# Will this change to a Trainium2 kernel pass its check?

The kernel runs 3 model parts in a row (loftr, wavlm, wan) on the 8 cores of one Trainium2 chip. It is written with Tile and Bass and kept as a source tree under src/, which a build step joins into one file. The check builds it, runs it in the instruction-level simulator with the race detector on, and compares the outputs with a reference. The source before the change passes.

## The change

~~~diff
--- a/src/loftr/front.py
+++ b/src/loftr/front.py
@@ -16,7 +16,7 @@
     s.at["percore"] = s.load(k["percore"][:, :], ins["percore"][bass.ds(me * 128, 128), :], k["percore"])
     for name in ("k", "v", "q"):
         s.tiles(("l", name), t["l_w" + name], ins["loftr_w_" + name])
-        if name == "q":
+        if name == "k":
             s.at["table"] = s.load(k["table"][:, :], ins["table"][:, 128:], k["table"])
     for lane, vectors in ((s.rows, (("g_a", 0), ("b_a", 6))), (s.small, (("g_m", 12), ("b_m", 18)))):
         for name, row in vectors:
--- a/src/schedule.py
+++ b/src/schedule.py
@@ -74,9 +74,6 @@
     wan.spread(h, k, n)
     wan.fold(h, n, range(0, 3))
     wan.keep_warm(h, k, 14)
-    x.after(w["w_xg1"][:, :, :, :])
-    x.gather((n["n_kv2g"][:, :, :, :, :].rearrange("p r t a c -> p r (t a c)"), flat3(n["n_kvs2"][:, :, :, :].rearrange("p t a c -> p t (a c)"))),
-             stream="quiet")
     with s.block(h, "stream_mod", gate=w["w_xg1"]):
         wan_loads.mod_columns(h, s, n, ins, 1)
     wavlm.feed_forward(h, k, w)
@@ -92,10 +89,7 @@
     x.gather((flat(n["n_ng"]), flat3(n["n_wn"])))
     wan.modulation(h, k, n, 1)
     x.gather((n["n_modg1"][:, :].rearrange("p (r c) -> p r c", r=8), n["n_msend1"][:, :]))
-    wan.normal_keys(h, k, n)
-    x.settle("quiet")
-    wan.turn_keys(h, k, n)
-    wan.keep_warm(h, k, 4)
+    wan.keep_warm(h, k, 8)
     with s.block(h, "stream_cq1", gate=n["n_ng"]):
         wan_loads.square(s, n, ins, "cq", range(1, 3))
         wan_loads.square(s, n, ins, "o", range(0, 2))
@@ -107,6 +101,9 @@
         wan_loads.square(s, n, ins, "o", range(2, 4))
     wan.self_attention(h, k, n)
     x.scatter((flat(n["n_recv"]), flat(n["n_send"])))
+    x.gather((n["n_kv2g"][:, :, :, :, :].rearrange("p r t a c -> p r (t a c)"), flat3(n["n_kvs2"][:, :, :, :].rearrange("p t a c -> p t (a c)"))),
+             stream="quiet")
+    x.settle("quiet")
     wan.keep_warm(h, k, 14)
     wan.spread_rest(h, n)
     wan.zeros(h, n)
--- a/src/wan/crosskv.py
+++ b/src/wan/crosskv.py
@@ -47,10 +47,11 @@
     dve.wait(act, norms.rsqrt(h, t["n_r2"][:, :], t["n_r2"][:, :], 1.0 / D, EPS))
     for tt in range(2):
         ins = nc.vector.tensor_scalar(_rows(t, tt), _rows(t, tt), t["n_r2"][:, tt : tt + 1], None, ALU.mult)
-    dve.up(ins)
-def turn_keys(h, k, t, banks):
+    return dve.up(ins)
+def turn_keys(h, k, t, banks, normed):
     nc, pe, act, dve = h.nc, h.pe, h.act, h.dve
     vecs = k["vecs2"]
+    pe.wait(dve, normed)
     act.wait(dve, dve.up(nc.vector.tensor_tensor(t["n_gg"][:, :], vecs[:, G_CQ : G_CQ + 12], vecs[:, G_CK : G_CK + 12], ALU.mult)))
     dve.wait(dve, dve.n)
     for b, bank in enumerate(banks):
--- a/src/wan/layer.py
+++ b/src/wan/layer.py
@@ -25,17 +25,6 @@
         h.pe.holds(*_names(t, "mem", "memT"), k["ident"], *h.bank[0:3])
         h.act.holds(t["n_memT"], h.bank[1])
         h.dve.holds(t["n_memT"], h.bank[0], h.bank[2])
-def normal_keys(h, k, t):
-    with h.section("wan_normal_keys"):
-        crosskv.normal_keys(h, k, t)
-        h.act.holds(*_names(t, "kv2g", "junk", "r2"))
-        h.dve.holds(*_names(t, "kv2g", "r2"))
-def turn_keys(h, k, t):
-    with h.section("wan_turn_keys"):
-        crosskv.turn_keys(h, k, t, h.bank[0:3])
-        h.pe.holds(t["n_kv2g"], k["ident"], *h.bank[0:3])
-        h.act.holds(*_names(t, "gg", "k2T"), h.bank[1])
-        h.dve.holds(*_names(t, "gg", "k2T"), k["vecs2"], h.bank[0], h.bank[2])
 def spread(h, k, t):
     with h.section("wan_spread"):
         mod.slot_bias(h, k, t, h.bank[5], mod.spread(h, t, 0))
@@ -94,15 +83,17 @@
 def token_stages(h, k, t, w):
     with h.section("wan_tokens"):
         x2b = tokens.output(h, k, t, w["w_y"][:, :, :])
-        q = tokens.queries(h, k, t, x2b)
-        cmix = tokens.cross(h, k, t, q)
+        normed = crosskv.normal_keys(h, k, t)
+        tokens.queries(h, k, t, x2b)
+        crosskv.turn_keys(h, k, t, [h.bank[i] for i in (3, 4, 2)], normed)
+        cmix = tokens.cross(h, k, t)
         x3b = tokens.cross_output(h, k, t, cmix)
         tokens.second_norm(h, k, t, x3b)
         h.table(GELU)
         h.pe.holds(*_names(t, "mixB", "bias", "x2b", "sq", "q2p", "k2T", "p2", "pT2", "kv2g", "cmix", "wco0", "wco1", "wco2", "wco3", "x3b"))
         h.pe.holds(k["pick64"], k["ones"], k["ident"], *h.bank)
-        h.act.holds(*_names(t, "x2", "x2b", "sq", "rs", "p2", "neg", "tot", "pT2", "cmix", "x3", "x3b", "c", "n", "mods"), *h.bank)
-        h.dve.holds(*_names(t, "mixB", "x2", "mods", "q2p", "rs", "neg", "tot", "p2", "pT2", "cmix", "x3", "c", "n"), w["w_y"], *h.bank)
+        h.act.holds(*_names(t, "x2", "x2b", "sq", "rs", "p2", "neg", "tot", "pT2", "cmix", "x3", "x3b", "c", "n", "mods", "kv2g", "junk", "r2", "gg", "k2T"), *h.bank)
+        h.dve.holds(*_names(t, "mixB", "x2", "mods", "q2p", "rs", "neg", "tot", "p2", "pT2", "cmix", "x3", "c", "n", "kv2g", "gg", "r2", "k2T"), w["w_y"], k["vecs2"], *h.bank)
 def feed_forward(h, k, t):
     with h.section("wan_ffn"):
         bias = k["vecs2"][:, B_UP : B_UP + 5]
--- a/src/wan/plan.py
+++ b/src/wan/plan.py
@@ -70,7 +70,7 @@
     ("n_rs", [128, 64], F32, "AC", 22528),
     ("n_hid", [112, 5, 512], BF16, "WM", 18432),
     ("n_y", [128, 12, 64], BF16, "AC", 0),
-    ("n_zero", [128, 768], BF16, "AC", 33472),
+    ("n_zero", [128, 768], BF16, "AC", 36864),
     ("n_ynat0", [64, 768], BF16, "AC", 3072),
     ("n_ynat1", [64, 768], BF16, "AC", 4608),
     ("n_yall0", [64, 8, 768], BF16, "WM", 0),
--- a/src/wan/tokens.py
+++ b/src/wan/tokens.py
@@ -56,7 +56,6 @@
             kk = 6 * b + i
             ins = nc.tensor.matmul(total, lhsT=k["ones"][:, :], rhs=t["n_sq"][:, kk, :], start=kk == 0, stop=kk == KT - 1)
     act.wait(pe, pe.up(ins))
-    filler(h, k, h.bank[3])(4)
     scale = norms.rsqrt(h, t["n_rs"][:, :], total, 1.0 / D, EPS, factor=math.log(SCALE))
     dve.wait(act, scale)
     rs = t["n_rs"][:, :].unsqueeze(1).unsqueeze(1).to_broadcast([128, 3, 2, N])
@@ -64,10 +63,11 @@
         out = t["n_q2p"][:, 3 * b : 3 * b + 3, 0:4:3, :]
         ins = nc.vector.tensor_tensor(out, bank[:, 0:384].rearrange("p (a e n) -> p a e n", e=2, n=N), rs, ALU.mult)
     return dve.up(ins)
-def cross(h, k, t, q):
+def cross(h, k, t):
     have = []
     nc, pe, act, dve = h.nc, h.pe, h.act, h.dve
-    pe.wait(dve, q)
+    pe.wait(dve, dve.n)
+    pe.wait(act, act.n)
     def score(pair, out):
         for hh in range(2):
             ins = nc.tensor.matmul(
~~~

## Review

The diff moves the quiet gather of n_kv2g behind self-attention, folds key normalisation and turning into the wan_tokens section, and moves n_zero. What order of calls does src/schedule.py have around these places before the change?

~~~text
$ cat -n src/schedule.py | sed -n '40,119p'
40	    wavlm.zeros(h, k, w)
41	    x.scatter((l["l_got"][:, :], l["l_send"][:, :]), pattern=ROWS)
42	    with s.block(h, "stream_loftr_o", gate=l["l_got"]):
43	        loftr_front.later_loads(s, l, ins, ("o",))
44	    loftr.queries(h, k, l)
45	    loftr.prefix(h, k, l)
46	    x.scatter((l["l_pab"][:, :], l["l_pre"][:, :]), pattern=ROWS)
47	    loftr.inside(h, k, l)
48	    wan.mem_columns(h, k, n)
49	    with s.block(h, "stream_wavlm", gate=l["l_pab"], small=[s.late, s.bias]):
50	        loftr_front.later_loads(s, l, ins, ("mup", "mdown"))
51	        wavlm_loads.bias_loads(s.bias, nc.sync, w, ins)
52	        wavlm_loads.loads(s, w, ins, ("k", "v", "q"))
53	        wavlm_loads.small_loads(h, s.late, nc.sync, k, w, ins)
54	        wan_loads.vector_rows(h, s.late, nc.sync, k["rows2"], ins)
55	    loftr.closing(h, k, l, n)
56	    loftr.feed_forward(h, k, l)
57	    wavlm.project(h, s, k, w, l["l_y"], l["l_y"][:, :, 0:NA])
58	    window(x, w)
59	    loftr.rows_out(h, k, l)
60	    wan.keep_warm(h, k, 16)
61	    with s.block(h, "stream_raw", gate=w["w_vn"], small=[s.late]):
62	        wavlm_loads.loads(s, w, ins, ("o",))
63	        wan_loads.mod_columns(h, s, n, ins, 0)
64	        wavlm_loads.ffn_loads(s, w, ins)
65	        wan_loads.slot_columns(h, s, n, ins)
66	        wan_loads.late_small(h, s.late, nc.sync, n, ins)
67	    wavlm.attention(h, k, w)
68	    wavlm.vector_table(h, k, w)
69	    wan.cond(h, k, n)
70	    wan.modulation(h, k, n, 0)
71	    x.gather((n["n_modg0"][:, :].rearrange("p (r c) -> p r c", r=8), n["n_msend0"][:, :]))
72	    wavlm.close_attention(h, k, w, l["l_y"], l["l_y"][:, :, 0:NA])
73	    x.gather(*((flat(w[f"w_xg{c}"]), flat3(w[f"w_nb{c}"])) for c in range(2)))
74	    wan.spread(h, k, n)
75	    wan.fold(h, n, range(0, 3))
76	    wan.keep_warm(h, k, 14)
77	    x.after(w["w_xg1"][:, :, :, :])
78	    x.gather((n["n_kv2g"][:, :, :, :, :].rearrange("p r t a c -> p r (t a c)"), flat3(n["n_kvs2"][:, :, :, :].rearrange("p t a c -> p t (a c)"))),
79	             stream="quiet")
80	    with s.block(h, "stream_mod", gate=w["w_xg1"]):
81	        wan_loads.mod_columns(h, s, n, ins, 1)
82	    wavlm.feed_forward(h, k, w)
83	    x.scatter(*((flat(w[f"w_parts{c}"]), flat(w[f"w_part{c}"])) for c in range(2)))
84	    wan.rope_tables(h, k, n)
85	    wan.fold(h, n, range(3, 6))
86	    wan.keep_warm(h, k, 8)
87	    with s.block(h, "stream_cq3", gate=w["w_parts1"]):
88	        wan_loads.square(s, n, ins, "cq", range(3, 4))
89	        wan_loads.square(s, n, ins, "cq", range(0, 1))
90	    wavlm.finish(h, k, w)
91	    wan.input_norm(h, k, n, w)
92	    x.gather((flat(n["n_ng"]), flat3(n["n_wn"])))
93	    wan.modulation(h, k, n, 1)
94	    x.gather((n["n_modg1"][:, :].rearrange("p (r c) -> p r c", r=8), n["n_msend1"][:, :]))
95	    wan.normal_keys(h, k, n)
96	    x.settle("quiet")
97	    wan.turn_keys(h, k, n)
98	    wan.keep_warm(h, k, 4)
99	    with s.block(h, "stream_cq1", gate=n["n_ng"]):
100	        wan_loads.square(s, n, ins, "cq", range(1, 3))
101	        wan_loads.square(s, n, ins, "o", range(0, 2))
102	    wan.queries_keys(h, k, n)
103	    x.gather((n["n_sg"][:, :], n["n_srow"][:, :]), pattern="R p f -> S (R p) f")
104	    wan.values_rope(h, k, n)
105	    wan.keep_warm(h, k, 6, bank=5)
106	    with s.block(h, "stream_co", gate=n["n_sg"]):
107	        wan_loads.square(s, n, ins, "o", range(2, 4))
108	    wan.self_attention(h, k, n)
109	    x.scatter((flat(n["n_recv"]), flat(n["n_send"])))
110	    wan.keep_warm(h, k, 14)
111	    wan.spread_rest(h, n)
112	    wan.zeros(h, n)
113	    wavlm.rows_out(h, k, w)
114	    with s.block(h, "stream_last", gate=n["n_recv"]):
115	        wan_loads.square(s, n, ins, "co", range(0, 4))
116	    wan.token_stages(h, k, n, w)
117	    with s.block(h, "stream_ffn", small=[s.bias]):
118	        wan_loads.feed_forward(s, n, ins)
119	        for rows in (y0, y1):
~~~

src/schedule.py lines 77-79 and 95-97 hold the old quiet gather, its settle and the two key sections, all ahead of queries_keys at line 102; after the change the gather follows line 109. Hazards so far: n_kv2g, n_kvs2, n_zero and n_k2T sharing bytes with tiles alive later, the queue order, and PSUM banks 2 to 4. Where does src/wan/plan.py place each tile?

~~~text
$ cat -n src/wan/plan.py | sed -n '1,80p'
1	from src.common.arena import BF16, F32
2	ROWS = [
3	    ("n_wmod0", [128, 12, 384], BF16, "W1", 36864),
4	    ("n_wmod1", [128, 12, 768], BF16, "W1", 46080),
5	    *((f"n_wo{q}", [128, 3, 1536], BF16, "W1", 9216 * q) for q in range(4)),
6	    *((f"n_wcq{q}", [128, 3, 1536], BF16, "W1", 36864 + 9216 * q) for q in range(4)),
7	    *((f"n_wco{q}", [128, 3, 1536], BF16, "W2", 9216 * q) for q in range(4)),
8	    ("n_wup", [128, 12, 560], BF16, "W1", 0),
9	    ("n_wdown", [112, 5, 1536], BF16, "W1", 13440),
10	    *((f"n_hg{c}", [128, 8, 3, 64], BF16, "W1", 36864 + 3072 * c) for c in range(4)),
11	    *((f"n_part{c}", [128, 8, 3, 64], BF16, "W1", 49152 + 3072 * c) for c in range(4)),
12	    *((f"n_parts{c}", [128, 8, 3, 64], BF16, "W1", 61440 + 3072 * c) for c in range(4)),
13	    ("n_raw", [128, 12, 3, 256], BF16, "W1", 0),
14	    ("n_wckv", [128, 12, 384], BF16, "WM", 18432),
15	    ("n_wf", [128, 6, 6, 128], BF16, "WF", 0),
16	    ("n_mem", [128, 2, 1536], BF16, "W2", 36864),
17	    ("n_memT", [128, 12, 256], BF16, "W2", 27648),
18	    ("n_junk", [128, 1536], BF16, "AC", 33472),
19	    ("n_junk32", [128, 2, 3, 128], F32, "W2", 30720),
20	    ("n_kvs2", [128, 2, 2, 192], BF16, "WM", 12288),
21	    ("n_kv2g", [128, 8, 2, 2, 192], BF16, "WM", 0),
22	    ("n_k2T", [128, 12, 256], BF16, "WM", 12288),
23	    ("n_modg0", [128, 24], F32, "CK", 15456),
24	    ("n_modg1", [128, 48], F32, "CK", 15552),
25	    ("n_mods", [128, 72], F32, "CK", 15744),
26	    ("n_sc", [128, 12], BF16, "CK", 16032),
27	    ("n_mod0", [128, 12], BF16, "CK", 16064),
28	    ("n_bslot", [128, 8], F32, "CK", 16096),
29	    ("n_btmp", [128, 6], F32, "CK", 16320),
30	    ("n_msend0", [128, 3], F32, "CK", 16160),
31	    ("n_msend1", [128, 6], F32, "CK", 16192),
32	    ("n_gg", [128, 12], F32, "CK", 16224),
33	    ("n_r2", [128, 2], F32, "CK", 16288),
34	    ("n_bias", [12, 4, 128], BF16, "CK", 7264),
35	    ("n_bckv", [1, 384], BF16, "CK", 5152),
36	    ("n_wn", [128, 6, 64], BF16, "AC", 29888),
37	    ("n_ng", [128, 8, 6, 64], BF16, "W2", 18432),
38	    ("n_csn", [128, 12, 64], BF16, "W1", 64512),
39	    ("n_dup", [128, 12, 128], BF16, "W2", 24576),
40	    ("n_cs", [128, 2, 768], BF16, "WM", 24576),
41	    ("n_kq", [128, 1792], BF16, "AC", 0),
42	    ("n_rot", [128, 1792], BF16, "AC", 3584),
43	    ("n_sqr", [128, 2, 512], BF16, "AC", 7168),
44	    ("n_t1", [128, 2, 512], BF16, "AC", 9216),
45	    ("n_t2", [128, 2, 512], BF16, "AC", 33472),
46	    ("n_rk", [128, 512], F32, "AC", 11264),
47	    ("n_p", [128, 3, 512], BF16, "AC", 13312),
48	    ("n_v", [128, 4, 256], BF16, "AC", 16384),
49	    ("n_pT", [128, 4, 768], BF16, "WM", 18432),
50	    ("n_srow", [1, 1024], BF16, "AC", 25280),
51	    ("n_sg", [8, 1024], BF16, "AC", 31424),
52	    ("n_neg", [128, 6], F32, "AC", 23296),
53	    ("n_tot", [128, 6], F32, "AC", 23328),
54	    ("n_rq", [128, 6], F32, "AC", 23360),
55	    ("n_send", [128, 8, 2, 64], BF16, "AC", 18432),
56	    ("n_recv", [128, 8, 2, 64], BF16, "AC", 20480),
57	    ("n_mixB", [128, 4, 64], BF16, "AC", 22784),
58	    ("n_x2", [128, 12, 64], F32, "W2", 36864),
59	    ("n_x2b", [128, 12, 64], BF16, "W2", 39936),
60	    ("n_x3", [128, 12, 64], F32, "W2", 41472),
61	    ("n_x3b", [128, 12, 64], BF16, "W2", 44544),
62	    ("n_q2p", [128, 6, 4, 64], BF16, "AC", 0),
63	    ("n_p2", [128, 6, 256], BF16, "AC", 3072),
64	    ("n_pT2", [128, 12, 128], BF16, "AC", 6144),
65	    ("n_cmix", [128, 12, 64], BF16, "AC", 9216),
66	    ("n_c", [128, 12, 64], F32, "AC", 10752),
67	    ("n_sq", [128, 12, 64], BF16, "AC", 13824),
68	    ("n_n", [128, 12, 64], BF16, "AC", 15360),
69	    *((f"n_h3{c}", [128, 3, 64], BF16, "AC", 16896 + 384 * c) for c in range(4)),
70	    ("n_rs", [128, 64], F32, "AC", 22528),
71	    ("n_hid", [112, 5, 512], BF16, "WM", 18432),
72	    ("n_y", [128, 12, 64], BF16, "AC", 0),
73	    ("n_zero", [128, 768], BF16, "AC", 33472),
74	    ("n_ynat0", [64, 768], BF16, "AC", 3072),
75	    ("n_ynat1", [64, 768], BF16, "AC", 4608),
76	    ("n_yall0", [64, 8, 768], BF16, "WM", 0),
77	    ("n_yall1", [64, 8, 768], BF16, "AC", 6144),
78	]
~~~

src/wan/plan.py puts n_kv2g at WM 0 (8*2*2*192*2 = 12288 bytes), n_kvs2 and n_k2T both at WM 12288, n_junk at AC 33472 (3072 bytes, ending at 36544) and n_zero newly at AC 36864. Which lines in the WavLM plan name WM or AC?

~~~text
$ grep -rnE '"(WM|AC)"' src/wavlm
src/wavlm/plan.py:16:    ("w_kg", [128, 4, 6, 64], BF16, "AC", 12288),
src/wavlm/plan.py:17:    ("w_ks", [128, 6, 64], BF16, "AC", 18432),
src/wavlm/plan.py:18:    ("w_neg", [128, 6], F32, "AC", 19200),
src/wavlm/plan.py:19:    ("w_sum", [128, 6], F32, "AC", 19232),
src/wavlm/plan.py:20:    ("w_x1", [128, 6, 64], F32, "AC", 19456),
src/wavlm/plan.py:21:    ("w_x1b", [128, 6, 64], BF16, "AC", 20992),
src/wavlm/plan.py:22:    ("w_rs", [128, 64], F32, "AC", 21760),
src/wavlm/plan.py:23:    ("w_sq", [128, 6, 64], BF16, "AC", 22016),
src/wavlm/plan.py:24:    ("w_p", [128, 6, 256], BF16, "AC", 25280),
src/wavlm/plan.py:25:    ("w_pT", [128, 12, 128], BF16, "AC", 28352),
src/wavlm/plan.py:26:    ("w_c", [128, 6, 64], F32, "AC", 31424),
src/wavlm/plan.py:27:    ("w_n", [128, 6, 64], F32, "AC", 32960),
src/wavlm/plan.py:28:    *((f"w_nb{c}", [128, 3, 64], BF16, "AC", 34496 + 384 * c) for c in range(2)),
src/wavlm/plan.py:29:    ("w_hid", [128, 3, 512], BF16, "AC", 35264),
src/wavlm/plan.py:33:    ("w_x2", [128, 6, 64], F32, "AC", 25280),
src/wavlm/plan.py:34:    ("w_x2b", [128, 6, 64], BF16, "AC", 26816),
src/wavlm/plan.py:35:    ("w_y", [128, 6, 64], BF16, "AC", 27584),
src/wavlm/plan.py:36:    ("w_ynat", [64, 768], BF16, "AC", 28352),
~~~

w_hid at AC 35264 spans to 35264 + 3*512*2 = 38336, and n_zero at 36864 ends at 36864 + 768*2 = 38400. src/wan/plan.py imports from src/common/arena.py: how large is AC, and how does the arena guard bytes that two tiles share?

~~~text
$ cat -n src/common/arena.py | sed -n '1,60p'
1	from concourse import mybir
2	BF16, F32 = mybir.dt.bfloat16, mybir.dt.float32
3	SIZES = dict(W1=73728, W2=46080, WM=27648, WF=9216, CK=16384, AC=38912)
4	def region_starts():
5	    at, out = 0, {}
6	    for name, size in SIZES.items():
7	        out[name] = at
8	        at += size
9	    return out, at
10	STARTS, TOTAL = region_starts()
11	class Arena:
12	    def __init__(self, nc):
13	        self.nc = nc
14	        self.base = -(-nc.sbuf_base // 32) * 32
15	        self.fence = nc.alloc_sbuf_tensor("arena", [128, TOTAL], mybir.dt.uint8, align_bytes=32)
16	        self.placed = {}
17	    def place(self, name, shape, dtype, region, offset=0):
18	        size = mybir.dt.size(dtype)
19	        for n in shape[1:]:
20	            size *= n
21	        assert offset % 32 == 0 and offset + size <= SIZES[region], (name, offset, size, region)
22	        t = self.nc.alloc_sbuf_tensor_at(name, list(shape), dtype, offset=self.base + STARTS[region] + offset)
23	        self.placed[name] = t
24	        return t
25	    def plan(self, rows):
26	        return {name: self.place(name, shape, dtype, region, offset) for name, shape, dtype, region, offset in rows}
~~~

src/common/arena.py line 3 gives AC 38912 bytes, so n_zero ends inside. Lines 17-24 place each tile at a fixed offset and assert its alignment and that it fits its region, with no check on shared bytes. Where are section and holds, and the gather, settle, after and stream handling defined?

~~~text
$ grep -rnE 'def (section|holds|gather|scatter|settle|after|block|table|filler|keep_warm|window|up|wait|load|tiles|spread_rest|zeros|normal_keys|turn_keys)\b|^class |"table"\]' src
src/wan/tokens.py:8:def tiles(bank, n=N):
src/wan/layer.py:18:def keep_warm(h, k, count, bank=7):
src/wan/layer.py:28:def normal_keys(h, k, t):
src/wan/layer.py:33:def turn_keys(h, k, t):
src/wan/layer.py:44:def spread_rest(h, t):
src/wan/layer.py:89:def zeros(h, t):
src/wan/crosskv.py:42:def normal_keys(h, k, t):
src/wan/crosskv.py:51:def turn_keys(h, k, t, banks):
src/wan/loads.py:8:    def up(dst, src):
src/wavlm/layer.py:19:def zeros(h, k, t):
src/wavlm/exchange.py:1:def window(x, t):
src/wavlm/qkv.py:19:    def up(dst, src):
src/schedule.py:32:    ins["table"] = nc.inline_tensor(consts.table_data(), name="table_in")[:, :]
src/common/warm.py:6:def filler(h, k, bank):
src/common/arena.py:11:class Arena:
src/common/stream.py:4:class Stream:
src/common/stream.py:11:    def block(self, h, name, gate=None, small=()):
src/common/stream.py:18:    def load(self, dst, src, holds, engine=None):
src/common/stream.py:27:    def tiles(self, key, dst, w, ks=None):
src/common/lanes.py:3:class Lane:
src/common/lanes.py:6:    def up(self, ins, by=1):
src/common/lanes.py:13:    def wait(self, lane, count):
src/common/lanes.py:16:    def holds(self, *tensors, at=None):
src/common/lanes.py:18:class Hands:
src/common/lanes.py:34:    def table(self, name):
src/common/lanes.py:37:    def section(self, name, extra=()):
src/common/root.py:1:class Rows:
src/common/consts.py:61:    e, t = h.nc.gpsimd, k["table"]
src/common/ffn.py:4:def up(h, *, x, w, bias, hid, tiles, rows, banks):
src/common/exchange.py:7:class Exchange:
src/common/exchange.py:13:    def settle(self, stream):
src/common/exchange.py:43:    def gather(self, *pairs, pattern=GATHER, stream=None):
src/common/exchange.py:45:    def scatter(self, *pairs, pattern=SCATTER):
src/common/exchange.py:47:    def after(self, arrived):
src/loftr/front.py:15:    s.at["eye"] = s.load(k["eye"][:, :], ins["table"][:, 0:128], k["eye"])
src/loftr/front.py:20:            s.at["table"] = s.load(k["table"][:, :], ins["table"][:, 128:], k["table"])
src/loftr/front.py:65:    def wait(tile, kk):
src/build.py:43:class Module:
src/build.py:158:def load(name):
~~~

The exchange queue is in src/common/exchange.py, the lanes in src/common/lanes.py. What do gather, settle and after do with streams and semaphores?

~~~text
$ cat -n src/common/exchange.py | sed -n '1,60p'
1	from contextlib import ExitStack
2	from src.common.direct import send_all
3	ALL = [list(range(8))]
4	RING = 8
5	STREAMS = 3
6	GATHER, SCATTER, ROWS = "R p f -> S p R f", "R p S f -> S p R f", "R (S p) f -> S (R p) f"
7	class Exchange:
8	    def __init__(self, tc):
9	        self.tc, self.last, self.open, self.taken, self.turn = tc, None, {}, 0, 0
10	    def settle_all(self):
11	        for stream in list(self.open):
12	            self.settle(stream)
13	    def settle(self, stream):
14	        if stream in self.open:
15	            cc, slot, count, sources, _ = self.open.pop(stream)
16	            cc.wait_inc(slot, count, acquire_for_writing=sources, block_collective=True)
17	    def _take(self, slots, stream):
18	        self.settle(stream)
19	        self.taken += slots
20	        for other in [o for o, sends in self.open.items() if self.taken - sends[-1] > RING]:
21	            self.settle(other)
22	    def _sends(self, pairs, stream=None, **how):
23	        tc = self.tc
24	        if stream is None:
25	            stream = self.turn % STREAMS
26	            self.turn += 1
27	        with ExitStack() as stack:
28	            if self.last is not None:
29	                stack.enter_context(tc.issue_after(self.last))
30	            self._take(len(pairs) + 1, stream)
31	            outs = [dst for dst, _ in pairs]
32	            cc = stack.enter_context(tc.collective(replica_groups=ALL, shared_outs=outs, sems=len(pairs) + 1, stream=stream))
33	            *slots, sent = cc.sems
34	            incs = [
35	                cc.remote_dma_broadcast_einops(dst, src, remote_sem=got, local_sem=sent, **how)
36	                for got, (dst, src) in zip(slots, pairs)
37	            ]
38	            for got, inc, (dst, _) in zip(slots, incs, pairs):
39	                cc.wait_inc(got, inc, acquire=[dst])
40	            own = tc.nc.gpsimd.remote_dma_broadcast_local_sem_inc * len(pairs)
41	            self.open[stream] = (cc, sent, own, [src for _, src in pairs], self.taken - len(pairs) - 1)
42	            self.last = cc.last_trigger.ins
43	    def gather(self, *pairs, pattern=GATHER, stream=None):
44	        self._sends(pairs, stream=stream, repeat=pattern)
45	    def scatter(self, *pairs, pattern=SCATTER):
46	        self._sends(pairs, rearrange=pattern)
47	    def after(self, arrived):
48	        pool = self.tc.nc.gpsimd
49	        with self.tc.issue_after(self.last):
50	            gate = pool.keepalive_nop([pool.lower_ap(arrived)])
51	        self.last = gate.ins
52	    def direct(self, outs, parcels, targets, stream):
53	        tc = self.tc
54	        with ExitStack() as stack:
55	            if self.last is not None:
56	                stack.enter_context(tc.issue_after(self.last))
57	            self._take(len(outs) + 1, stream)
58	            cc = stack.enter_context(tc.collective(
59	                replica_groups=ALL, shared_outs=outs, sems=len(outs) + 1, stream=stream, alternate_barrier_sems=True))
60	            send_all(tc, cc, parcels, targets, outs)
~~~

Stream None in exchange.py cycles over 3 numbers while "quiet" stands apart. Line 16 waits for a send through wait_inc naming its sources, here n_kvs2, and the new settle precedes token_stages. The list named src/common/lanes.py as the home of up, wait, holds and section. How are the counts kept and what do holds and section give to Tile?

~~~text
$ cat -n src/common/lanes.py | sed -n '1,75p'
1	from contextlib import contextmanager
2	LN_EXP, GELU = "natural_log_exp_and_others", "gelu_apprx_tanh_and_others"
3	class Lane:
4	    def __init__(self, tc, engine, name):
5	        self.e, self.sem, self.n, self.held = engine, tc.alloc_semaphore(name), 0, []
6	    def up(self, ins, by=1):
7	        ins.then_inc(self.sem, by)
8	        self.n += by
9	        return self.n
10	    def then(self, ins):
11	        self.wait(self, self.up(ins))
12	        return self.n
13	    def wait(self, lane, count):
14	        if count:
15	            self.e.wait_ge(lane.sem, count)
16	    def holds(self, *tensors, at=None):
17	        self.held.append((at, [t[:] for t in tensors]))
18	class Hands:
19	    def __init__(self, tc):
20	        self.tc, self.nc = tc, tc.nc
21	        nc = tc.nc
22	        self.pe, self.act, self.dve, self.pool = (
23	            Lane(tc, e, n) for e, n in ((nc.tensor, "pe"), (nc.scalar, "act"), (nc.vector, "dve"), (nc.gpsimd, "pool"))
24	        )
25	        self.sp = Lane(tc, nc.sync, "sp")
26	        self.lanes = [self.pe, self.act, self.dve, self.pool, self.sp]
27	        self._me = {}
28	        self.bank = [nc.alloc_psum_tensor(f"bank{i}", [128, 512]) for i in range(8)]
29	    def me(self, engine):
30	        key = str(engine.engine)
31	        if key not in self._me:
32	            self._me[key] = engine.partition_id()
33	        return self._me[key]
34	    def table(self, name):
35	        self.nc.scalar.preload_act_table_set(name)
36	    @contextmanager
37	    def section(self, name, extra=()):
38	        done = {}
39	        lanes = [*self.lanes, *extra]
40	        for lane in lanes:
41	            lane.n, lane.held = 0, []
42	        with self.tc.tile_critical(name=name, done=done):
43	            yield
44	            for lane in lanes:
45	                assert lane.n or not lane.held, f"{name}: {lane.sem} holds tensors but never counts"
46	                if lane.n:
47	                    done[(lane.sem, lane.n)] = []
48	                for at, tensors in lane.held:
49	                    done.setdefault((lane.sem, at or lane.n), []).extend(tensors)
~~~

In src/wan/crosskv.py, the diff makes normal_keys return a DVE count that turn_keys has PE wait on. Which engine touches n_kv2g, n_junk, n_r2 and n_k2T, and under which waits?

~~~text
$ cat -n src/wan/crosskv.py | sed -n '1,80p'
1	import math
2	from concourse import mybir
3	from src.common import norms
4	from src.wan.config import D, EPS, G_CK, G_CQ
5	ALU, ACT = mybir.AluOpType, mybir.ActivationFunctionType
6	BF16 = mybir.dt.bfloat16
7	def turn_mem(h, k, t, banks):
8	    nc, pe, act, dve = h.nc, h.pe, h.act, h.dve
9	    for b, bank in enumerate(banks):
10	        view = bank[:, :].bitcast(BF16)
11	        for i in range(4):
12	            for tt in range(2):
13	                at = i * 256 + tt * 128
14	                src = t["n_mem"][:, tt, (b * 4 + i) * 128 : (b * 4 + i) * 128 + 128]
15	                ins = nc.tensor.transpose(view[:, at : at + 128], src, k["ident"][:, :])
16	        turned = pe.up(ins)
17	        lane, copy = (act, nc.scalar.copy) if b % 2 else (dve, nc.vector.tensor_copy)
18	        lane.wait(pe, turned)
19	        have = lane.up(copy(t["n_memT"][:, b * 4 : b * 4 + 4, :], view.rearrange("p (k r) -> p k r", r=256)))
20	        pe.wait(lane, have)
21	def project(h, k, t, banks):
22	    nc, pe = h.nc, h.pe
23	    counts = []
24	    for tt, bank in enumerate(banks):
25	        out = bank[:, 0:384]
26	        nc.tensor.matmul(out, lhsT=k["ones"][0:1, :], rhs=t["n_bckv"][0:1, :], start=True, stop=False)
27	        for kk in range(12):
28	            ins = nc.tensor.matmul(out, lhsT=t["n_memT"][:, kk, tt * 128 : tt * 128 + 128], rhs=t["n_wckv"][:, kk, :], start=False, stop=kk == 11)
29	        counts.append(pe.up(ins))
30	    return counts
31	def store(h, t, banks, counts):
32	    nc, act, dve = h.nc, h.act, h.dve
33	    for tt, bank in enumerate(banks):
34	        lane, copy = (act, nc.scalar.copy) if tt else (dve, nc.vector.tensor_copy)
35	        lane.wait(h.pe, counts[tt])
36	        lane.holds(t["n_kvs2"], at=lane.up(copy(t["n_kvs2"][:, tt, :, :], bank[:, 0:384].rearrange("p (a c) -> p a c", a=2))))
37	def pieces(head):
38	    core, at = divmod(head * 128, 192)
39	    return [(core, at, 128, 0)] if at <= 64 else [(core, at, 64, 0), (core + 1, 0, 64, 64)]
40	def _rows(t, tt):
41	    return t["n_kv2g"][:, :, tt, 0, :]
42	def normal_keys(h, k, t):
43	    nc, act, dve = h.nc, h.act, h.dve
44	    for tt in range(2):
45	        junk = t["n_junk"][:, :].rearrange("p (r c) -> p r c", r=8)
46	        act.then(nc.scalar.activation(junk, _rows(t, tt), ACT.Square, accum_out=t["n_r2"][:, tt : tt + 1]))
47	    dve.wait(act, norms.rsqrt(h, t["n_r2"][:, :], t["n_r2"][:, :], 1.0 / D, EPS))
48	    for tt in range(2):
49	        ins = nc.vector.tensor_scalar(_rows(t, tt), _rows(t, tt), t["n_r2"][:, tt : tt + 1], None, ALU.mult)
50	    dve.up(ins)
51	def turn_keys(h, k, t, banks):
52	    nc, pe, act, dve = h.nc, h.pe, h.act, h.dve
53	    vecs = k["vecs2"]
54	    act.wait(dve, dve.up(nc.vector.tensor_tensor(t["n_gg"][:, :], vecs[:, G_CQ : G_CQ + 12], vecs[:, G_CK : G_CK + 12], ALU.mult)))
55	    dve.wait(dve, dve.n)
56	    for b, bank in enumerate(banks):
57	        view = bank[:, :].bitcast(BF16)
58	        for i in range(4):
59	            head = b * 4 + i
60	            for tt in range(2):
61	                for core, c, width, row in pieces(head):
62	                    out = view[row : row + width, i * 256 + tt * 128 : i * 256 + tt * 128 + 128]
63	                    ins = nc.tensor.transpose(out, _rows(t, tt)[:, core, c : c + width], k["ident"][:, :])
64	        turned = pe.up(ins)
65	        lane = act if b % 2 else dve
66	        lane.wait(pe, turned)
67	        for i in range(4):
68	            head = b * 4 + i
69	            out, src, g = t["n_k2T"][:, head, :], view[:, i * 256 : i * 256 + 256], t["n_gg"][:, head : head + 1]
70	            if lane is act:
71	                ins = nc.scalar.activation(out, src, ACT.Copy, scale=g)
72	            else:
73	                ins = nc.vector.tensor_scalar(out, src, g, None, ALU.mult)
74	        lane.up(ins)
~~~

The diff changes src/wan/tokens.py: queries loses its filler on bank 3, and cross waits on dve.n and act.n. Which banks, tiles and waits do output, queries and cross use?

~~~text
$ cat -n src/wan/tokens.py | sed -n '1,80p'
1	import math
2	from concourse import mybir
3	from src.common import attend, matmul, norms
4	from src.common.warm import filler
5	from src.wan.crosskv import pieces
6	from src.wan.config import D, EPS, GATE1, KT, N, SCALE, SCALE2, SHIFT2
7	ALU, ACT = mybir.AluOpType, mybir.ActivationFunctionType
8	def tiles(bank, n=N):
9	    return bank[:, 0 : 6 * n].rearrange("p (k n) -> p k n", n=n)
10	def quarters(t, name):
11	    return lambda k: t[f"n_w{name}{k // 3}"][:, k % 3, :]
12	def gated(h, t, *, banks, done, gate, base, out, at=0):
13	    nc, dve = h.nc, h.dve
14	    counts = []
15	    for b, bank in enumerate(banks):
16	        cols = slice(at + 6 * b, at + 6 * b + 6)
17	        dve.wait(h.pe, done[b])
18	        dve.then(nc.vector.tensor_tensor(
19	            t[out][:, cols, :], tiles(bank), t["n_mods"][:, gate + 6 * b : gate + 6 * b + 6].unsqueeze(2).to_broadcast([128, 6, N]), ALU.mult))
20	        counts.append(dve.up(nc.vector.tensor_tensor(t[out][:, cols, :], t[out][:, cols, :], base(b), ALU.add)))
21	    return counts
22	def halves(wait, counts):
23	    return [lambda c=c: wait(c) for c in counts]
24	def output(h, k, t, y):
25	    nc, pe, act, dve = h.nc, h.pe, h.act, h.dve
26	    recv = t["n_recv"]
27	    pairs = recv[:, :, :, :].rearrange("p (j e) a n -> p j e a n", e=2)
28	    mixB = dve.up(nc.vector.tensor_tensor(t["n_mixB"][:, :, :], pairs[:, :, 0, 1, :], pairs[:, :, 1, 1, :], ALU.add))
29	    def mix(head):
30	        j, i = divmod(head, 3)
31	        return t["n_mixB"][:, j, :] if i == 1 else recv[:, 2 * j + i // 2, 0, :]
32	    done = matmul.square(
33	        h, banks=h.bank[2:4], w=quarters(t, "o"), x=mix, bias=t["n_bias"][:, 0, :], pick=k["pick64"],
34	        ready=[lambda: pe.wait(dve, mixB), lambda: None])
35	    pe.holds(*(t[f"n_wo{q}"] for q in range(4)), t["n_recv"], at=done[1])
36	    filler(h, k, h.bank[5])(3)
37	    x2 = gated(h, t, banks=h.bank[2:4], done=done, gate=GATE1, base=lambda b: y, out="n_x2")
38	    counts = []
39	    for b in range(2):
40	        act.wait(dve, x2[b])
41	        counts.append(act.up(nc.scalar.copy(t["n_x2b"][:, 6 * b : 6 * b + 6, :], t["n_x2"][:, 6 * b : 6 * b + 6, :])))
42	    return counts
43	def queries(h, k, t, x2b):
44	    nc, pe, act, dve = h.nc, h.pe, h.act, h.dve
45	    banks = h.bank[5:7]
46	    done = matmul.square(
47	        h, banks=banks, w=quarters(t, "cq"), x=t["n_x2b"], bias=t["n_bias"][:, 1, :], pick=k["pick64"],
48	        ready=halves(lambda c: pe.wait(act, c), x2b))
49	    pe.holds(*(t[f"n_wcq{q}"] for q in range(4)), at=done[1])
50	    total = h.bank[7][:, 0:N]
51	    for b, bank in enumerate(banks):
52	        act.wait(pe, done[b])
53	        sq = act.up(nc.scalar.activation(t["n_sq"][:, 6 * b : 6 * b + 6, :], tiles(bank), ACT.Square))
54	        pe.wait(act, sq)
55	        for i in range(6):
56	            kk = 6 * b + i
57	            ins = nc.tensor.matmul(total, lhsT=k["ones"][:, :], rhs=t["n_sq"][:, kk, :], start=kk == 0, stop=kk == KT - 1)
58	    act.wait(pe, pe.up(ins))
59	    filler(h, k, h.bank[3])(4)
60	    scale = norms.rsqrt(h, t["n_rs"][:, :], total, 1.0 / D, EPS, factor=math.log(SCALE))
61	    dve.wait(act, scale)
62	    rs = t["n_rs"][:, :].unsqueeze(1).unsqueeze(1).to_broadcast([128, 3, 2, N])
63	    for b, bank in enumerate(banks):
64	        out = t["n_q2p"][:, 3 * b : 3 * b + 3, 0:4:3, :]
65	        ins = nc.vector.tensor_tensor(out, bank[:, 0:384].rearrange("p (a e n) -> p a e n", e=2, n=N), rs, ALU.mult)
66	    return dve.up(ins)
67	def cross(h, k, t, q):
68	    have = []
69	    nc, pe, act, dve = h.nc, h.pe, h.act, h.dve
70	    pe.wait(dve, q)
71	    def score(pair, out):
72	        for hh in range(2):
73	            ins = nc.tensor.matmul(
74	                out, lhsT=t["n_q2p"][:, pair, 2 * hh : 2 * hh + 2, :], rhs=t["n_k2T"][:, 2 * pair + hh, :],
75	                start=hh == 0, stop=hh == 1, skip_group_check=True,
76	            )
77	        return ins
78	    done = attend.weights(
79	        h, k, score=score, banks=h.bank[0:3], p=t["n_p2"], pT=t["n_pT2"], neg=t["n_neg"], total=t["n_tot"], turn_banks=h.bank[3:5],
80	        fill=filler(h, k, h.bank[7]),
~~~

In token_stages the later waits on dve.n and act.n follow the key copies. In the tail of src/wan/layer.py, who writes n_zero and what follows self_attention?

~~~text
$ cat -n src/wan/layer.py | sed -n '80,140p'
80	        h.act.holds(t["n_v"], *h.bank[6:8])
81	        h.dve.holds(*_names(t, "v", "kq", "cs", "t1", "t2", "rot"), *h.bank[0:4], *h.bank[6:8])
82	def self_attention(h, k, t):
83	    with h.section("wan_selfatt"):
84	        keys, rq = selfatt.scales(h, k, t)
85	        selfatt.attention(h, k, t, keys, rq)
86	        h.pe.holds(*_names(t, "sg", "rot", "p", "v", "pT"), k["ones"], k["ident"], *h.bank)
87	        h.act.holds(*_names(t, "rk", "rq", "p", "neg", "tot", "pT", "send", "bslot"), *h.bank)
88	        h.dve.holds(*_names(t, "rk", "rq", "rot", "p", "neg", "tot", "pT", "send", "bslot"), k["percore"], *h.bank)
89	def zeros(h, t):
90	    with h.section("wan_zeros"):
91	        h.nc.gpsimd.memset(t["n_zero"][:, :], 0.0)
92	        h.pool.up(h.nc.gpsimd.memset(t["n_q2p"][:, :, 1:3, :], 0.0))
93	        h.pool.holds(t["n_q2p"], t["n_zero"])
94	def token_stages(h, k, t, w):
95	    with h.section("wan_tokens"):
96	        x2b = tokens.output(h, k, t, w["w_y"][:, :, :])
97	        q = tokens.queries(h, k, t, x2b)
98	        cmix = tokens.cross(h, k, t, q)
99	        x3b = tokens.cross_output(h, k, t, cmix)
100	        tokens.second_norm(h, k, t, x3b)
101	        h.table(GELU)
102	        h.pe.holds(*_names(t, "mixB", "bias", "x2b", "sq", "q2p", "k2T", "p2", "pT2", "kv2g", "cmix", "wco0", "wco1", "wco2", "wco3", "x3b"))
103	        h.pe.holds(k["pick64"], k["ones"], k["ident"], *h.bank)
104	        h.act.holds(*_names(t, "x2", "x2b", "sq", "rs", "p2", "neg", "tot", "pT2", "cmix", "x3", "x3b", "c", "n", "mods"), *h.bank)
105	        h.dve.holds(*_names(t, "mixB", "x2", "mods", "q2p", "rs", "neg", "tot", "p2", "pT2", "cmix", "x3", "c", "n"), w["w_y"], *h.bank)
106	def feed_forward(h, k, t):
107	    with h.section("wan_ffn"):
108	        bias = k["vecs2"][:, B_UP : B_UP + 5]
109	        x = _names(t, *(f"hg{c}" for c in range(4)))
110	        have = ffn.up(h, x=x, w=t["n_wup"], bias=bias, hid=t["n_hid"], tiles=UP_TILES, rows=UP_ROWS, banks=h.bank)
111	        h.pool.wait(h.act, have[0])
112	        for b in range(2):
113	            ins = h.nc.gpsimd.memset(t[f"n_yall{b}"][:, :, :], 0.0)
114	        h.pool.up(ins)
115	        h.pool.holds(*_names(t, "yall0", "yall1"))
116	        part = _names(t, *(f"part{c}" for c in range(4)))
117	        ffn.down(h, hid=t["n_hid"], w=t["n_wdown"], part=part, tiles=UP_TILES, rows=UP_ROWS, banks=h.bank, have=have, reuse=UP_TILES)
118	        h.pe.holds(*x, *_names(t, "wup", "wdown", "hid"), *h.bank)
119	        h.act.holds(t["n_hid"], k["vecs2"], *h.bank)
120	        h.dve.holds(*h.bank)
121	def finish(h, k, t):
122	    with h.section("wan_finish"):
123	        close.finish(h, k, t)
124	        h.pe.holds(*_names(t, "parts0", "parts1", "parts2", "parts3", "bias", "y"), k["pick64"], k["ident"], *h.bank[0:4])
125	        h.act.holds(*_names(t, "x2", "y"), *h.bank[0:4])
126	        h.dve.holds(*_names(t, "x2", "x3", "mods"), *h.bank[0:4])
~~~

src/wan/layer.py lines 89-93 have Pool clear n_zero and n_q2p's middle columns, and lines 110-113 clear n_yall0 at WM 0 after an ACT wait inside the later wan_ffn section. What does matmul.square wait for, and does square run each ready before writing its banks?

~~~text
$ grep -rnE 'def (square|rsqrt|bias_cols)|ready|wait\(|then\(|\.up\(|for |activation' src/common/matmul.py
3:def bias_cols(nc, out, bias, pick, tiles, n, first=0):
10:    for t in range(tiles):
11:        for k in ks:
13:                wait(t, k)
25:    for o, i in zip(outs, ins):
29:    for i, bank in enumerate(banks):
33:        for k in range(kt):
35:                wait(i, k)
38:def square(h, *, banks, w, x, bias, pick, ready, n=64):
40:    for b, bank in enumerate(banks):
42:    for half in range(2):
43:        ready[half]()
44:        for b, bank in enumerate(banks):
47:                counts.append(h.pe.up(ins))
~~~

src/common/matmul.py lines 40-47 show that square writes its bias before the first ready and runs ready for both halves, so PE has waited for both x2b counts before turn_keys touches banks 3 and 2. n_zero's new bytes (AC 36864 to 38400) cover w_hid up to 38336; does the WavLM section that uses w_hid hold it?

~~~text
$ cat -n src/wavlm/layer.py | sed -n '14,75p'
14	def vector_table(h, k, t):
15	    with h.section("vectors"):
16	        vectors.turn(h, k["vecs2"], k["rows2"], 0, ROWS_USED, k["ident"], h.bank[7])
17	        h.pe.holds(k["rows2"], k["ident"], h.bank[7])
18	        h.dve.holds(k["vecs2"], h.bank[7])
19	def zeros(h, k, t):
20	    with h.section("wavlm_zeros"):
21	        h.nc.gpsimd.memset(k["rows2"][:, :], 0.0)
22	        h.pool.up(h.nc.gpsimd.memset(t["w_qbd"][:, :, :, :], 0.0))
23	        h.pool.holds(t["w_qbd"], k["rows2"])
24	def attention(h, k, t):
25	    with h.section("wavlm_attend"):
26	        attend.window_attention(h, k, t)
27	        h.pe.holds(*_names(t, "kg", "qbd", "pos", "p", "vn", "pT"), k["ident"], k["flip"], *h.bank[0:5], h.bank[7])
28	        h.act.holds(*_names(t, "p", "pT", "neg", "sum", "mixT"), *h.bank[0:5])
29	        h.dve.holds(*_names(t, "p", "pT", "neg", "sum", "mixT"), *h.bank[0:5])
30	def close_attention(h, k, t, src, view):
31	    with h.section("wavlm_close"):
32	        used = [h.bank[2], *h.bank[6:8]]
33	        close.project(h, k, t, view)
34	        h.table(GELU)
35	        h.pe.holds(*_names(t, "mixT", "wo", "bias", "x1b", "sq"), k["pick64"], k["ones"], k["ident"], *used)
36	        h.act.holds(*_names(t, "x1", "x1b", "c", "sq", "rs", "n"), k["vecs2"], *used)
37	        h.dve.holds(*_names(t, "x1", "c", "rs", "n"), src, k["vecs2"], *used)
38	def feed_forward(h, k, t):
39	    with h.section("wavlm_ffn"):
40	        bias = k["vecs2"][:, B_UP : B_UP + FF_TILES]
41	        x = _names(t, "xg0", "xg1")
42	        have = ffn.up(h, x=x, w=t["w_wup"], bias=bias, hid=t["w_hid"], tiles=FF_TILES, rows=128, banks=h.bank)
43	        h.table(LN_EXP)
44	        ffn.down(h, hid=t["w_hid"], w=t["w_wdown"], part=_names(t, "part0", "part1"), tiles=FF_TILES, rows=128, banks=h.bank, have=have, reuse=FF_TILES)
45	        h.pe.holds(*x, *_names(t, "wup", "wdown", "hid"), *h.bank)
46	        h.act.holds(t["w_hid"], k["vecs2"], *h.bank)
47	        h.dve.holds(*h.bank)
48	def finish(h, k, t):
49	    with h.section("wavlm_finish"):
50	        used = [h.bank[2], *h.bank[6:8]]
51	        close.finish(h, k, t)
52	        h.pe.holds(*_names(t, "parts0", "parts1", "bias", "x2b", "sq"), k["pick64"], k["ident"], k["ones"], *used)
53	        h.dve.holds(*_names(t, "x2", "n", "c", "rs", "y"), k["vecs2"], *used)
54	        h.act.holds(*_names(t, "x2", "x2b", "c", "sq", "rs", "y"), k["vecs2"], *used)
55	def rows_out(h, k, t):
56	    with h.section("wavlm_rows"):
57	        close.token_major(h, k, t)
58	        h.pe.holds(t["w_y"], k["ident"], h.bank[3])
59	        h.act.holds(t["w_ynat"], h.bank[3])
~~~

src/wavlm/layer.py lines 45-46 hold w_hid on PE and ACT. No conflict was found in the lines read; open are the inner scheduling of critical sections and Tile's tracking by bytes, which no read line showed. Does the changed kernel pass the check?

## Verdict

1. The change alters these things, among others: the table load comes earlier; the quiet gather follows the n_recv scatter and settles at once; the key work enters wan_tokens; turn_keys uses banks 3, 4, 2; n_zero moves to AC 36864.
2. Memory: in the WM rows of src/wan/plan.py, n_kvs2 (12288 to 13824) and n_kv2g (0 to 12288) meet no tile live in the longer interval. n_junk ends at 33472 + 3072 = 36544, below n_zero, which ends at 38400 of 38912. w_hid is held at wavlm/layer.py lines 45-46. Old n_zero would have shared n_junk's bytes.
3. n_k2T overwrites n_kvs2: exchange.py line 16 names the source, and the settle still precedes turn_keys.
4. Lost section order: PE waits for normed; cross waits for dve.n and act.n, which cover q2p, k2T, and banks 2 to 4. Banks 2 and 3 were read by DVE before the x2b counts that square waits for (matmul.py line 43). The new holds name kv2g, junk, r2, gg, k2T and vecs2.
5. Queue: the settle waits for local sends; each core keeps one sequence, so no cycle appears.
6. Heaviest risk: step 3, which likely comes out ordered. Tile's tracking by bytes and its section scheduling were not read and stay open.

Forecast: passes.

## The check

~~~text
tile_stack_loftr_wavlm_wan.py: 40 modules, 2068 lines
Relative error of output 0 in the simulator: 3.018e-03
Relative error of output 1 in the simulator: 8.434e-03
Relative error of output 2 in the simulator: 8.074e-03
1 passed
~~~

## What the pass rests on

The changed kernel passed, with relative errors of 3.018e-03, 8.434e-03 and 8.074e-03 on outputs 0 to 2. A replacement for the lost section border is PE's wait for normed in src/wan/crosskv.py. Without that line, does the race detector find PE's transposes unordered with DVE's scaling of n_kv2g?

pe.wait(dve, normed) in turn_keys guards PE's transposes of the key rows of n_kv2g against DVE's scaling of those rows in place in normal_keys. The old section border ordered the two; inside wan_tokens, the waits of PE read so far, ahead of the first transpose, are for mixB, for ACT's x2b copies and for ACT's squares in queries. ACT's x2b counts come before ACT's rsqrt of the keys, and its counts of the squares come after it, yet DVE scales after that rsqrt, so none of them covers the scaling. Without the wait the kernel should fail with a data race on n_kv2g.

~~~diff
--- a/src/wan/crosskv.py
+++ b/src/wan/crosskv.py
@@ -51,7 +51,6 @@
 def turn_keys(h, k, t, banks, normed):
     nc, pe, act, dve = h.nc, h.pe, h.act, h.dve
     vecs = k["vecs2"]
-    pe.wait(dve, normed)
     act.wait(dve, dve.up(nc.vector.tensor_tensor(t["n_gg"][:, :], vecs[:, G_CQ : G_CQ + 12], vecs[:, G_CK : G_CK + 12], ALU.mult)))
     dve.wait(dve, dve.n)
     for b, bank in enumerate(banks):
~~~

Data race: the build should succeed, then the race detector should stop the run with a RaceCondition on n_kv2g between a DVE tensor_scalar of normal_keys (write) and a PE transpose of turn_keys (read) in src/wan/crosskv.py.

~~~text
tile_stack_loftr_wavlm_wan.py: 40 modules, 2067 lines
E   concourse.bass_interp.WorkerRaceCondition: Worker process crashed during simulation: 1 (exit code 1), 2 (exit code 1), 3 (exit code 1), 4 (exit code 1), 5 (exit code 1), 6 (exit code 1), 8 (exit code 1)
E   Worker 1 raised bass_rust.RaceCondition: Single-core race (core 0)
E   READ(timed_kernel/n_kv2g_219) without proper synchronization with prior op WRITE(timed_kernel/n_kv2g_219) which is DVE instruction #164, but this READ is only synchronized with DVE instructions through #163.
E   Prior Instruction I-4212 : DVE TensorScalarPtr wait:S[DMAHOSTGEN2_88]>=48 out=[dt.bfloat16@timed_kernel/n_kv2g_219_set:[[6144, 128], [768, 8], [1, 192]]] in=[dt.bfloat16@timed_kernel/n_kv2g_219_set:[[6144, 128], [768, 8], [1, 192]], dt.float32@timed_kernel/n_r2_231_set:[[2, 128], [1, 1]]] op0=AluOpType.mult reverse0=False op1=AluOpType.bypass reverse1=False apply_transpose=False is_tensor_scalar_addr=False is_scalar_tensor_tensor=False is_tensor_tensor_scan=False negate_second_output=False  layer=timed_kernel
E   Current Instruction I-4390 :  PE Matmult wait:S[DMAHOSTGEN2_88]>=48 out=[dt.bfloat16@bank3_set:[[1024, 128], [1, 128]]] in=[dt.bfloat16@timed_kernel/ident_94_set:[[128, 128], [1, 128]], dt.bfloat16@timed_kernel/n_kv2g_219_set:[[6144, 128], [1, 128]]] start_tensor_calc=True stop_tensor_calc=True is_transpose=True tile_size=(128, 128) tile_position=(0, 0)  layer=timed_kernel
E   Prior WRITE AP: PhysicalAccessPattern(ap=[[6144, 128], [768, 8], [1, 192]], offset=0, dtype=dt.bfloat16, dynamic_ap_info=None, memref='timed_kernel/n_kv2g_219', memsetref='timed_kernel/n_kv2g_219_set', shape_register=None, bass_ap=None)
E   Current READ AP: PhysicalAccessPattern(ap=[[6144, 128], [1, 128]], offset=0, dtype=dt.bfloat16, dynamic_ap_info=None, memref='timed_kernel/n_kv2g_219', memsetref='timed_kernel/n_kv2g_219_set', shape_register=None, bass_ap=None)
E   Shadow view of prior WRITE:1941
E   Shadow view of current READ:487
E   Prior Instruction Traceback:
E     File "test_sim_stack_loftr_wavlm_wan.py", line 1161, in test_tile_stack_loftr_wavlm_wan
E       _rtest()
E     File "test_sim_stack_loftr_wavlm_wan.py", line 867, in test_tile_stack_loftr_wavlm_wan
E       _ret = tile_stack_loftr_wavlm_wan_kernel(tc, ins, outs)
E     File "src/main.py:17, in tile_stack_loftr_wavlm_wan_kernel
E       schedule__run(tc, ins, outs)
E     File "src/schedule.py:113, in schedule__run
E       wan_layer__token_stages(h, k, n, w)
E     File "src/wan/layer.py:86, in wan_layer__token_stages
E       normed = wan_crosskv__normal_keys(h, k, t)
E     File "src/wan/crosskv.py:49, in wan_crosskv__normal_keys
E       ins = nc.vector.tensor_scalar(wan_crosskv___rows(t, tt), wan_crosskv___rows(t, tt), t["n_r2"][:, tt : tt + 1], None, wan_crosskv__ALU.mult)
E   Current Instruction Traceback:
E     File "test_sim_stack_loftr_wavlm_wan.py", line 1161, in test_tile_stack_loftr_wavlm_wan
E       _rtest()
E     File "test_sim_stack_loftr_wavlm_wan.py", line 867, in test_tile_stack_loftr_wavlm_wan
E       _ret = tile_stack_loftr_wavlm_wan_kernel(tc, ins, outs)
E     File "src/main.py:17, in tile_stack_loftr_wavlm_wan_kernel
E       schedule__run(tc, ins, outs)
E     File "src/schedule.py:113, in schedule__run
E       wan_layer__token_stages(h, k, n, w)
E     File "src/wan/layer.py:88, in wan_layer__token_stages
E       wan_crosskv__turn_keys(h, k, t, [h.bank[i] for i in (3, 4, 2)], normed)
E     File "src/wan/crosskv.py:63, in wan_crosskv__turn_keys
E       ins = nc.tensor.transpose(out, wan_crosskv___rows(t, tt)[:, core, c : c + width], k["ident"][:, :])
E   caused by RuntimeError: in instruction I-4390: OpDebugInfo(OpDebugInfoData { op_name: None, tensorizer_id: None, filename: Some("tile_stack_loftr_wavlm_wan.py"), lineno: Some(733), bass_funcname: Some("wan_crosskv__turn_keys"), kernel_name: Some("test_tile_stack_loftr_wavlm_wan:timed_kernel"), 
E   (The other workers' errors are in this exception's `raised`, and on stderr.)
1 failed
~~~

## Why

In the changed src/wan/crosskv.py, normal_keys returns the DVE count of its in-place scaling of n_kv2g, and turn_keys makes PE wait for it before its transposes; both now run inside the wan_tokens section of src/wan/layer.py, where they had been two sections. With that wait the check passed. With pe.wait(dve, normed) alone removed, worker 1 raised RaceCondition: a PE transpose into bank3 (crosskv.py line 63) read n_kv2g synchronized with DVE through #163, while the scaling (line 49) was DVE instruction #164. The runs do not isolate the other parts, such as n_zero's move, the banks of turn_keys, the quiet gather's new place or the waits in cross. The key scaling and the transposes passed as two sections before the change and in one section with PE's wait on DVE, and raced in one section without it.

Read before the verdict: src/schedule.py:40-119, src/wan/plan.py:1-80, src/common/arena.py:1-60, src/common/exchange.py:1-60, src/common/lanes.py:1-75, src/wan/crosskv.py:1-80, src/wan/tokens.py:1-80, src/wan/layer.py:80-140, src/wavlm/layer.py:14-75.
